# Will this change to a Trainium2 kernel pass its check?

The kernel runs 3 model parts in a row (unet, mamba780, pythia1b) on the 8 cores of one Trainium2 chip. It is written with Tile and Bass and kept as a source tree under src/, which a build step joins into one file. The check builds it, runs it in the instruction-level simulator with the race detector on, and compares the outputs with a reference. The source before the change passes.

## The change

~~~diff
--- a/src/mamba/plan.py
+++ b/src/mamba/plan.py
@@ -6,7 +6,7 @@
 KC = CHUNKS + EXTRA
 PLAN = pack("CONST", 4096, [("tri", (P, 128), F32), ("ones_f", (P, 128), F32), ("mask4", (P, 512), BF), ("mask_f", (P, 512), F32)])
 PLAN += pack("MW", 0, [("win", (P, KC, WIDTH), BF)])
-PLAN += pack("CONST", 1632, [("tri_bf", (P, 128), BF), ("dah", (P, 18), BF), ("dal", (P, 18), BF)])
+PLAN += pack("CONST", 1632, [("tri_bf", (P, 128), BF), ("dah", (P, 18), BF), ("dal", (P, 18), BF), ("gT24", (P, 3, 24), BF)])
 PLAN += pack("MO", 0, [("wom", (P, 24, OUT), BF)])
 PLAN += pack("UG", 0, [("G", (P, 24, 384), BF)])
 PLAN += pack("UA", 6400, [
@@ -17,7 +17,7 @@
     ("link", (P, 384), BF), ("put2", (P, 2, 128), BF), ("y1a", (P, 3, OUT_A), BF), ("y1b", (P, 3, OUT_B), BF), ("xb", (P, 3, OUT_B), BF),
     ("G24", (P, 24, 24), BF), ("ssg24", (24, 8), F32), ("y24", (24, OUT), BF), ("x24", (24, OUT), BF)])
 PLAN += pack("MA", 0, [("sq", (P, CHUNKS, 384), BF)])
-PLAN += pack("MA", 0, [("sz", (P, 3, MINE), BF), ("mg", (P, 3, MINE), BF), ("gT", (P, 3, 384), BF), ("gT24", (P, 3, 24), BF), ("sqj", (P, MINE), BF)])
+PLAN += pack("MA", 0, [("sz", (P, 3, MINE), BF), ("mg", (P, 3, MINE), BF), ("gT", (P, 3, 384), BF), ("sqj", (P, MINE), BF)])
 PLAN += pack("MA", 7680, [("Rb", (P, 384), F32), ("uS", (P, 5, 392), BF), ("valT", (P, 3, 384), BF), ("putT", (P, 384), BF), ("getT", (P, 384), BF)])
 PLAN += pack("MA", 16992, [
     ("dg", (P, 20, 128), BF), ("dskip", (P, 3, 128), BF), ("mvrow", (17, 128), BF), ("trow", (4, 640), BF), ("brow3", (1, 18), BF),
--- a/src/pythia/attention.py
+++ b/src/pythia/attention.py
@@ -1,13 +1,12 @@
 from src.common.kernel import ACT, ALU, AXIS, BF
 from src.common.stream import RING, TURN, ring
-from src.pythia.config import HEAD, PAST, TOK
+from src.pythia.config import PAST, SCALE, TOK
 from src.pythia.plan import L_VP
 def scores(k, bank_t, bank):
-    s, pe, v, ap, dv = k.sb, k.pe, k.dve, k.sem("pa.pe"), k.sem("pa.dv")
-    qk = s["qk"]
-    v.wait_ge(k.sem("pq.dv"), 4)
-    v.tensor_tensor(s["prod"][:], qk[:, 0], qk[:, 1], ALU.mult).then_inc(dv, 1)
-    pe.wait_ge(k.sem("pq.dv"), 4)
+    s, pe, v, ap, dv, qk = k.sb, k.pe, k.dve, k.sem("pa.pe"), k.sem("pa.dv"), k.sb["qk"]
+    v.wait_ge(k.sem("pq.dv"), 3)
+    v.scalar_tensor_tensor(s["prod"][:], qk[:, 0], SCALE, qk[:, 1], ALU.mult, ALU.mult).then_inc(dv, 1)
+    pe.wait_ge(k.sem("pq.dv"), 3)
     pe.wait_ge(k.sem("pk.ac"), 6)
     for b in range(TOK):
         for m in range(2):
@@ -25,29 +24,39 @@
     v.wait_ge(ap, 2)
     v.tensor_reduce(mx[:, 0:1], bank[0:TOK, 0 : PAST + 1], AXIS.X, ALU.max, negate=True).then_inc(dv, 1)
     a.wait_ge(dv, 3)
-    a.activation(s["pe1"][:], bank[0:TOK, 0 : PAST + 1], ACT.Exp, bias=mx[:, 0:1], accum_out=mx[:, 1:2]).then_inc(k.sem("pa.ac"), 1)
+    a.activation(s["pe1"][:, 0 : PAST + 1], bank[0:TOK, 0 : PAST + 1], ACT.Exp, bias=mx[:, 0:1], accum_out=mx[:, 1:2]).then_inc(k.sem("pa.ac"), 1)
     v.wait_ge(k.sem("pa.ac"), 1)
     v.reciprocal(mx[:, 2:3], mx[:, 1:2]).then_inc(dv, 1)
     v.wait_ge(dv, 4)
-    v.tensor_scalar(s["pn"][:, 0 : PAST + 1], s["pe1"][:], mx[:, 2:3], None, ALU.mult).then_inc(dv, 1)
-    v.tensor_scalar(s["dg24"][:], s["eye"][0:TOK, 0:TOK], s["pe1"][:, PAST : PAST + 1], mx[:, 2:3], ALU.mult, ALU.mult).then_inc(dv, 1)
-def mix(k, bank_p, bank):
+    eye = s["eye"][0:TOK, 0:TOK]
+    v.tensor_scalar(s["dg2"][:, 0], eye, mx[:, 2:3], None, ALU.mult).then_inc(dv, 1)
+    v.scalar_tensor_tensor(s["dg2"][:, 1], eye, mx[:, 2:3], s["pe1"][:, PAST : PAST + 1].to_broadcast([TOK, TOK]), ALU.mult, ALU.mult).then_inc(dv, 1)
+def turn(k, bank_p, bank_d):
     s, pe, v, ap, dv = k.sb, k.pe, k.dve, k.sem("pa.pe"), k.sem("pa.dv")
-    pe.wait_ge(dv, 5)
-    pe.transpose(bank_p[:].bitcast(BF)[:, 0:TOK], s["pn"][:, 0:PAST], s["eye_bf"][0:TOK, 0:TOK]).then_inc(ap, 1)
+    pe.wait_ge(k.sem("pa.ac"), 1)
+    pe.transpose(bank_p[:].bitcast(BF)[:, 0:TOK], s["pe1"][:, 0:PAST], s["eye_bf"][0:TOK, 0:TOK]).then_inc(ap, 1)
     v.wait_ge(ap, 3)
     v.tensor_copy(s["pT"][:], bank_p[:].bitcast(BF)[:, 0:TOK]).then_inc(dv, 1)
     pe.wait_ge(dv, 6)
-    pe.wait_ge(k.sem("pq.ac"), 1)
-    for m in range(2):
-        pe.matmul(bank[:, TOK * m : TOK * m + TOK], s["vn"][:, 128 * m : 128 * m + 128], s["dg24"][:], start=(m == 0), stop=False, skip_group_check=True)
+    pe.matmul(bank_d[:, 0 : 2 * TOK], s["ones_f"][0:TOK, :], s["dg2"][:].rearrange("p i t -> p (i t)")).then_inc(ap, 1)
+    v.wait_ge(ap, 4)
+    v.tensor_copy(s["rp"][:].rearrange("p i t -> p (i t)"), bank_d[:, 0 : 2 * TOK]).then_inc(dv, 1)
+    v.wait_ge(dv, 8)
+    v.wait_ge(k.sem("pq.dv"), 4)
+    v.tensor_tensor(s["vT"][:], s["vT"][:], s["rp"][:, 1].unsqueeze(1).to_broadcast([128, 2, TOK]), ALU.mult).then_inc(dv, 1)
+def mix(k, bank):
+    s, pe, v, ap, dv = k.sb, k.pe, k.dve, k.sem("pa.pe"), k.sem("pa.dv")
     pe.wait_ge(dv, 7)
     pe.wait_ge(ring(k, L_VP), TURN * (L_VP // RING + 1))
     for m in range(2):
         for b in range(TOK):
             mm = pe.matmul(bank[:, TOK * m + b : TOK * m + b + 1], s["vp"][:, b, 128 * m : 128 * m + 128], s["pT"][:, b : b + 1],
-                           start=False, stop=(m * b == TOK - 1), skip_group_check=True)
+                           start=(m + b == 0), stop=(m * b == TOK - 1), skip_group_check=True)
     mm.then_inc(ap, 1)
-    v.wait_ge(ap, 4)
-    v.tensor_copy(s["mixT"][:].rearrange("p m t -> p (m t)"), bank[:, 0 : 2 * TOK]).then_inc(dv, 1)
+    v.wait_ge(ap, 5)
+    v.wait_ge(dv, 9)
+    src = bank[:, 0 : 2 * TOK].rearrange("p (m t) -> p m t", m=2)
+    v.tensor_tensor(s["prod"][:], src, s["rp"][:, 0].unsqueeze(1).to_broadcast([128, 2, TOK]), ALU.mult).then_inc(dv, 1)
+    v.wait_ge(dv, 10)
+    v.tensor_tensor(s["mixT"][:], s["prod"][:], s["vT"][:], ALU.add).then_inc(dv, 1)
 
--- a/src/pythia/config.py
+++ b/src/pythia/config.py
@@ -10,7 +10,7 @@
 SHARD |= {f"pythia1b_{x}": (EIGHT, None) for x in ("w_o", "w_down")}
 SHARD |= {f"pythia1b_{x}": (EIGHT,) for x in ("b_q", "b_k", "b_v", "b_o", "b_up", "b_down")}
 SHARD |= {f"pythia1b_{x}": (None, EIGHT, None, None) for x in ("k_past", "v_past")}
-ROWS = (("g_a", 16), ("b_a", 16), ("g_m", 16), ("b_m", 16), ("b_q", 2), ("b_k", 2), ("b_up", 8), ("b_o", 2), ("b_down", 2))
-G_A, B_A, G_M, B_M, B_Q, B_K, B_UP, B_O, B_DOWN, COS, SIN = 0, 16, 32, 48, 64, 66, 68, 76, 78, 80, 81
-NROWS = 82
+ROWS = (("g_a", 16), ("b_a", 16), ("g_m", 16), ("b_m", 16), ("b_q", 2), ("b_k", 2), ("b_up", 8), ("b_o", 2), ("b_down", 2), ("b_v", 2))
+G_A, B_A, G_M, B_M, B_Q, B_K, B_UP, B_O, B_DOWN, B_V, COS, SIN = 0, 16, 32, 48, 64, 66, 68, 76, 78, 80, 82, 83
+NROWS = 84
 
--- a/src/pythia/ffn.py
+++ b/src/pythia/ffn.py
@@ -2,15 +2,16 @@
 from src.common.stream import RING, TURN, ring
 from src.pythia.config import B_UP, CHUNKS, TOK, UP
 from src.pythia.plan import L_UP0, L_UP1
-def up(k, bank):
+def up(k, bank, blocks):
     s, pe = k.sb, k.pe
     pe.wait_ge(k.sem("pn.m"), 4)
     for load in (L_UP0, L_UP1):
         pe.wait_ge(ring(k, load), TURN * (load // RING + 1))
-    for j in range(UP):
+    for j in blocks:
         for ch in range(CHUNKS):
             mm = pe.matmul(bank[:, TOK * j : TOK * j + TOK], s["wup"][:, ch, 128 * j : 128 * j + 128], s["hm"][:, ch], start=(ch == 0), stop=(ch == 15))
-    mm.then_inc(k.sem("pf.pe"), 1)
+    if UP - 1 in blocks:
+        mm.then_inc(k.sem("pf.pe"), 1)
 def gelu(k, bank):
     s, v, a = k.sb, k.dve, k.act
     v.wait_ge(k.sem("pf.pe"), 1)
--- a/src/pythia/norm.py
+++ b/src/pythia/norm.py
@@ -1,10 +1,12 @@
 from src.common.kernel import ALU, BF
-from src.pythia.config import B_A, B_M, CHUNKS, EPS, G_A, G_M, OWN, TOK
+from src.pythia.config import CHUNKS, EPS, OWN, TOK
 def statistics(k):
     s, v, dv, st = k.sb, k.dve, k.sem("pn.dv"), k.sb["lnst"]
     v.wait_ge(k.sem("mo.r"), 32)
-    for i in range(4):
-        v.bn_stats(st[:, 6 * i : 6 * i + 6], s["xrow"][:, 512 * (i % 3) : 512 * (i % 3) + 512]).then_inc(dv, 1)
+    for i in range(3):
+        v.bn_stats(st[:, 6 * i : 6 * i + 6], s["xrow"][:, 512 * i : 512 * i + 512]).then_inc(dv, 1)
+    v.wait_ge(dv, 1)
+    v.tensor_copy(st[:, 18:24], st[:, 0:6]).then_inc(dv, 1)
     v.wait_ge(dv, 4)
     v.bn_aggr(s["lnmv"][:], st[:]).then_inc(dv, 1)
     v.wait_ge(dv, 5)
@@ -13,29 +15,26 @@
     k.pool.tensor_tensor(s["lnr"][:], s["lnr"][:], s["neghalf"][0:TOK, 0:1], ALU.pow).then_inc(k.sem("pn.pool"), 1)
     v.wait_ge(k.sem("pn.pool"), 1)
     v.tensor_scalar(s["xh"][:], s["xrow"][:], s["lnmv"][:, 0:1], s["lnr"][:, 0:1], ALU.subtract, ALU.mult).then_inc(dv, 1)
-def turn(k, bank_x, bank_h):
-    s, pe, a, tp, ac = k.sb, k.pe, k.act, k.sem("pn.pe"), k.sem("pn.ac")
-    eye = s["eye_bf"][0:TOK, 0:TOK]
-    for src, bank, sem, value in (("xrow", bank_x, "mo.r", 32), ("xh", bank_h, "pn.dv", 7)):
-        pe.wait_ge(k.sem(sem), value)
-        for ch in range(OWN):
-            mm = pe.transpose(bank[:].bitcast(BF)[:, TOK * ch : TOK * ch + TOK], s[src][:, 128 * ch : 128 * ch + 128], eye)
-        mm.then_inc(tp, 1)
-    bx, bh = (b[:].bitcast(BF)[:, 0 : TOK * OWN].rearrange("p (c t) -> p c t", t=TOK) for b in (bank_x, bank_h))
-    a.wait_ge(tp, 1)
-    a.copy(s["xT"][:, 0:OWN], bx).then_inc(ac, 1)
-    a.copy(s["xT"][:, OWN:CHUNKS], bx[:, 0 : CHUNKS - OWN]).then_inc(ac, 1)
-    a.wait_ge(tp, 2)
-    a.copy(s["xhT"][:], bh).then_inc(ac, 1)
-def affine(k):
-    s = k.sb
-    for eng, out, tmp, gain, bias, sem in ((k.dve, "ha", "pt1", G_A, B_A, "pn.h"), (k.pool, "hm", "pt2", G_M, B_M, "pn.m")):
-        h, t, done = s[out], s[tmp], k.sem(sem)
-        eng.wait_ge(k.sem("pn.ac"), 3)
-        for n, (a, b) in enumerate(((0, OWN), (OWN, CHUNKS))):
-            shape = [128, b - a, TOK]
-            g, c = (s["pcol"][:, x + a : x + b].unsqueeze(2).to_broadcast(shape) for x in (gain, bias))
-            eng.tensor_tensor(t[:, a:b], s["xhT"][:, 0 : b - a], g, ALU.mult).then_inc(done, 1)
-            eng.wait_ge(done, 2 * n + 1)
-            eng.tensor_tensor(h[:, a:b], t[:, a:b], c, ALU.add).then_inc(done, 1)
+def turn(k, src, bank, sem, value):
+    k.pe.wait_ge(k.sem(sem), value)
+    for ch in range(OWN):
+        mm = k.pe.transpose(bank[:].bitcast(BF)[:, TOK * ch : TOK * ch + TOK], k.sb[src][:, 128 * ch : 128 * ch + 128], k.sb["eye_bf"][0:TOK, 0:TOK])
+    mm.then_inc(k.sem("pn.pe"), 1)
+def chunks(bank):
+    return bank[:].bitcast(BF)[:, 0 : TOK * OWN].rearrange("p (c t) -> p c t", t=TOK)
+def affine(k, i, out, bank):
+    s, v, done = k.sb, k.dve, k.sem(("pn.h", "pn.m")[i])
+    x, t, h = chunks(bank), s["pt1"], s[out]
+    v.wait_ge(k.sem("pg.dv"), 4)
+    v.wait_ge(k.sem("pn.pe"), 1)
+    if i:
+        v.wait_ge(k.sem("pn.h"), 4)
+    for n, (a, b) in enumerate(((0, OWN), (OWN, CHUNKS))):
+        v.tensor_tensor(t[:, a:b], x[:, 0 : b - a], s["pgain"][:, 2 * i, a:b], ALU.mult).then_inc(done, 1)
+        v.wait_ge(done, 2 * n + 1)
+        v.tensor_tensor(h[:, a:b], t[:, a:b], s["pgain"][:, 2 * i + 1, a:b], ALU.add).then_inc(done, 1)
+def residual(k, bank):
+    k.act.wait_ge(k.sem("pn.pe"), 2)
+    k.act.copy(k.sb["xT"][:, 0:OWN], chunks(bank))
+    k.act.copy(k.sb["xT"][:, OWN:CHUNKS], chunks(bank)[:, 0 : CHUNKS - OWN]).then_inc(k.sem("pn.ac"), 1)
 
--- a/src/pythia/output.py
+++ b/src/pythia/output.py
@@ -9,19 +9,20 @@
 def partial(k, bank):
     s, pe = k.sb, k.pe
     pe.wait_ge(k.sem("po.dv"), 1)
-    pe.wait_ge(k.sem("pn.ac"), 2)
+    pe.wait_ge(k.sem("pn.ac"), 1)
     pe.matmul(bank[:, 0 : TOK * CHUNKS], s["eye8"][:], s["xT"][:].rearrange("p c t -> p (c t)"), start=True, stop=False, skip_group_check=True)
-    for load in (L_DN0, L_DN1, L_PO):
+    pe.wait_ge(ring(k, L_PO), TURN * (L_PO // RING + 1))
+    pe.wait_ge(k.sem("pa.dv"), 11)
+    for o in range(CHUNKS):
+        for m in range(2):
+            pe.matmul(bank[:, TOK * o : TOK * o + TOK], s["pwo"][:, m, 128 * o : 128 * o + 128], s["mixT"][:, m], start=False, stop=False, skip_group_check=True)
+    for load in (L_DN0, L_DN1):
         pe.wait_ge(ring(k, load), TURN * (load // RING + 1))
     pe.wait_ge(k.sem("pf.ac"), 1)
     for o in range(CHUNKS):
         for j in range(UP):
-            pe.matmul(bank[:, TOK * o : TOK * o + TOK], s["wdown"][:, j, 128 * o : 128 * o + 128], s["hid"][:, j], start=False, stop=False, skip_group_check=True)
-    pe.wait_ge(k.sem("pa.dv"), 8)
-    for o in range(CHUNKS):
-        for m in range(2):
-            mm = pe.matmul(bank[:, TOK * o : TOK * o + TOK], s["pwo"][:, m, 128 * o : 128 * o + 128], s["mixT"][:, m], start=False,
-                           stop=(m == 1), skip_group_check=True)
+            mm = pe.matmul(bank[:, TOK * o : TOK * o + TOK], s["wdown"][:, j, 128 * o : 128 * o + 128], s["hid"][:, j], start=False,
+                           stop=(j == UP - 1), skip_group_check=True)
     mm.then_inc(k.sem("po.pe"), 1)
 def send(k, bank):
     s, v, p, dv = k.sb, k.dve, k.pool, k.sem("po.dv")
--- a/src/pythia/plan.py
+++ b/src/pythia/plan.py
@@ -7,12 +7,12 @@
 PLAN += pack("MA", 0, [("kp", (P, TOK, HEAD), BF)])
 PLAN += pack("UW", 0, [("wup", (P, CHUNKS, 128 * UP), BF)])
 PLAN += [("wdown", (P, UP, 2048), BF, "MW", 0), ("pwo", (P, 2, 2048), BF, "MW", 32768)]
-PLAN += pack("SPARE", 4352, [("prow", (NROWS, 128), BF), ("bvrow", (1, HEAD), BF), ("pcol", (P, NROWS), F32), ("rot", (64, 64), BF)])
+PLAN += pack("SPARE", 4352, [("prow", (NROWS, 128), BF), ("pcol", (P, NROWS), F32), ("rot", (64, 64), BF)])
 PLAN += pack("UA", 2560, [("xrow", (TOK, 128 * OWN), BF)])
 PLAN += pack("UA", 6400, [
-    ("xh", (TOK, 128 * OWN), BF), ("xhT", (P, OWN, TOK), BF), ("xT", (P, CHUNKS, TOK), BF), ("ha", (P, CHUNKS, TOK), BF), ("hm", (P, CHUNKS, TOK), BF),
-    ("pt1", (P, CHUNKS, TOK), F32), ("pt2", (P, CHUNKS, TOK), F32), ("qk", (P, 2, 2, TOK), BF), ("prod", (P, 2, TOK), F32), ("vn", (TOK, HEAD), BF),
-    ("sS", (P, TOK), F32), ("pe1", (TOK, 129), F32), ("pn", (TOK, 130), BF), ("pT", (P, TOK), BF), ("dg24", (TOK, TOK), BF), ("mixT", (P, 2, TOK), BF),
+    ("xh", (TOK, 128 * OWN), BF), ("xT", (P, CHUNKS, TOK), BF), ("ha", (P, CHUNKS, TOK), BF), ("hm", (P, CHUNKS, TOK), BF), ("pgain", (P, 4, CHUNKS, TOK), BF),
+    ("pt1", (P, CHUNKS, TOK), BF), ("qk", (P, 2, 2, TOK), BF), ("vT", (P, 2, TOK), F32), ("prod", (P, 2, TOK), F32), ("sS", (P, TOK), F32),
+    ("pe1", (TOK, 130), BF), ("pT", (P, TOK), BF), ("dg2", (TOK, 2, TOK), F32), ("rp", (P, 2, TOK), F32), ("mixT", (P, 2, TOK), BF),
     ("upb", (P, UP, TOK), F32), ("hid", (P, UP, TOK), BF), ("eye8", (P, 128), BF)])
 PLAN += pack("MA", 7680, [("rv", (P, 8, 2 * TOK), F32), ("y2row", (TOK, 2048), BF), ("po", (P, CHUNKS, TOK), F32), ("ysl", (P, 2, TOK), F32),
                           ("y2s", (TOK, HEAD), BF), ("lnst", (TOK, 24), F32), ("lnmv", (TOK, 2), F32), ("lnr", (TOK, 1), F32), ("smx", (TOK, 4), F32)])
--- a/src/pythia/prep.py
+++ b/src/pythia/prep.py
@@ -1,8 +1,8 @@
-from src.common.kernel import ALU, BF
+from src.common.kernel import ACT, ALU, BF
 from src.common.stream import RING, TURN, ring
-from src.pythia.config import COS, NROWS, ROT, ROWS, SIN, TOK
+from src.pythia.config import CHUNKS, COS, NROWS, ROT, ROWS, SCALE, SIN, TOK
 from src.pythia.plan import L_KP
-NVEC = len(ROWS) + 5
+NVEC = len(ROWS) + 4
 def dmas(k):
     s, ld, ins = k.sb, k.sem("pp.ld"), k.ins
     at = 0
@@ -12,7 +12,6 @@
     for row, name in ((COS, "cos"), (SIN, "sin")):
         for half in (0, ROT):
             k.act.dma_start(out=s["prow"][row : row + 1, half : half + ROT], in_=ins[f"pythia1b_{name}"]).then_inc(ld, 16)
-    k.act.dma_start(out=s["bvrow"][:], in_=ins["pythia1b_b_v"].unsqueeze(0)).then_inc(ld, 16)
 def columns(k, bank):
     s, pe, v, dv = k.sb, k.pe, k.dve, k.sem("pp.dv")
     b, eye, rot = bank[:].bitcast(BF), s["eye"], s["rot"]
@@ -38,5 +37,9 @@
             mm = pe.transpose(bank[:, 128 * i : 128 * i + 128], s["kp"][:, b0 + i, 128 * m : 128 * m + 128], s["eye_bf"][:])
         mm.then_inc(kp, 1)
         a.wait_ge(kp, g + 1)
-        a.copy(s["kT"][:, m, b0 : b0 + 8].rearrange("p b s -> p (b s)"), bank).then_inc(ka, 1)
+        a.activation(s["kT"][:, m, b0 : b0 + 8].rearrange("p b s -> p (b s)"), bank, ACT.Copy, scale=SCALE).then_inc(ka, 1)
+def gains(k):
+    for i in range(4):
+        src = k.sb["pcol"][:, CHUNKS * i : CHUNKS * i + CHUNKS].unsqueeze(2).to_broadcast([128, CHUNKS, TOK])
+        k.dve.tensor_copy(k.sb["pgain"][:, i], src).then_inc(k.sem("pg.dv"), 1)
 
--- a/src/pythia/qkv.py
+++ b/src/pythia/qkv.py
@@ -1,36 +1,29 @@
 from src.common.kernel import ALU
 from src.common.stream import RING, TURN, ring
-from src.pythia.config import B_K, B_Q, CHUNKS, HEAD, ROT, SCALE, TOK
+from src.pythia.config import B_K, B_Q, B_V, CHUNKS, ROT, TOK
 from src.pythia.plan import L_K, L_Q, L_V
-def project(k, bank, bank_v):
-    s, pe, qp = k.sb, k.pe, k.sem("pq.pe")
+WEIGHTS = (("pwq", L_Q), ("pwk", L_K), ("pwv", L_V))
+def project(k, i, bank):
+    s, pe = k.sb, k.pe
+    w, load = WEIGHTS[i]
     pe.wait_ge(k.sem("pn.h"), 4)
-    for i, (w, load) in enumerate((("pwq", L_Q), ("pwk", L_K))):
-        pe.wait_ge(ring(k, load), TURN * (load // RING + 1))
-        for m in range(2):
-            at = TOK * (2 * i + m)
-            for ch in range(CHUNKS):
-                mm = pe.matmul(bank[i][:, TOK * m : TOK * m + TOK], s[w][:, ch, 128 * m : 128 * m + 128], s["ha"][:, ch], start=(ch == 0), stop=(ch == 15))
-        mm.then_inc(qp, 1)
-    pe.wait_ge(ring(k, L_V), TURN * (L_V // RING + 1))
-    for ch in range(CHUNKS):
-        pe.matmul(bank_v[0:TOK, 0:HEAD], s["ha"][:, ch], s["pwv"][:, ch], start=(ch == 0), stop=False)
-    pe.matmul(bank_v[0:TOK, 0:HEAD], s["ones_bf"][0:1, 0:TOK], s["bvrow"][:], start=False, stop=True).then_inc(qp, 1)
-def finish(k, bank, bank_v, bank_r):
-    s, v, pe, a, qp, dv = k.sb, k.dve, k.pe, k.act, k.sem("pq.pe"), k.sem("pq.dv")
+    pe.wait_ge(ring(k, load), TURN * (load // RING + 1))
+    for m in range(2):
+        for ch in range(CHUNKS):
+            mm = pe.matmul(bank[:, TOK * m : TOK * m + TOK], s[w][:, ch, 128 * m : 128 * m + 128], s["ha"][:, ch], start=(ch == 0), stop=(ch == 15))
+    mm.then_inc(k.sem("pq.pe"), 1)
+def finish(k, banks, bank_r):
+    s, v, pe, qp, dv = k.sb, k.dve, k.pe, k.sem("pq.pe"), k.sem("pq.dv")
     qk = s["qk"]
-    for i, col in enumerate((B_Q, B_K)):
+    def biased(out, i, col):
         v.wait_ge(qp, 1 + i)
         bias = s["pcol"][:, col : col + 2].unsqueeze(2).to_broadcast([128, 2, TOK])
-        src = bank[i][:, 0 : 2 * TOK].rearrange("p (m t) -> p m t", m=2)
-        v.tensor_tensor(qk[:, i], src, bias, ALU.add).then_inc(dv, 1)
-        if i == 0:
-            v.wait_ge(dv, 1)
-            v.tensor_scalar(qk[:, 0], qk[:, 0], SCALE, None, ALU.mult).then_inc(dv, 1)
-    pe.wait_ge(dv, 3)
+        return v.tensor_tensor(out, banks[i][:, 0 : 2 * TOK].rearrange("p (m t) -> p m t", m=2), bias, ALU.add)
+    biased(qk[:, 0], 0, B_Q).then_inc(dv, 1)
+    biased(qk[:, 1], 1, B_K).then_inc(dv, 1)
+    pe.wait_ge(dv, 2)
     pe.matmul(bank_r[0 : 2 * ROT, 0 : 2 * TOK], s["rot"][:], qk[0 : 2 * ROT, :, 0, :]).then_inc(qp, 1)
     v.wait_ge(qp, 4)
     v.tensor_copy(qk[0 : 2 * ROT, :, 0, :], bank_r[0 : 2 * ROT, 0 : 2 * TOK].rearrange("p (i t) -> p i t", i=2)).then_inc(dv, 1)
-    a.wait_ge(qp, 3)
-    a.copy(s["vn"][:], bank_v[0:TOK, 0:HEAD]).then_inc(k.sem("pq.ac"), 1)
+    biased(s["vT"][:], 2, B_V).then_inc(dv, 1)
 
--- a/src/schedule.py
+++ b/src/schedule.py
@@ -106,6 +106,7 @@
     k.pe.wait_ge(k.sem("mg.out"), 1)
     m_output.last24(k, b[4])
     m_output.hand_over(k)
+    p_prep.gains(k)
     gate.send(k)
     k.sp.wait_ge(k.sem("mo.r"), 32)
     stream.issue(k, pythia.L_DN1, weights[2:])
@@ -113,25 +114,31 @@
     on_rank0_wait(k, "un.rows", got)
 def pythia_layer(k, y1):
     b = k.ps
+    load_table(k, EXP)
     p_output.begin(k)
     p_norm.statistics(k)
-    p_norm.turn(k, b[0], b[3])
-    p_norm.affine(k)
-    p_qkv.project(k, (b[1], b[2]), b[6])
-    p_qkv.finish(k, (b[1], b[2]), b[6], b[0])
-    load_table(k, EXP)
-    p_attention.scores(k, b[3], b[5])
-    ffn.up(k, b[4])
+    p_norm.turn(k, "xh", b[3], "pn.dv", 7)
+    p_norm.affine(k, 0, "ha", b[3])
+    p_norm.affine(k, 1, "hm", b[3])
+    for i, bank in enumerate((b[1], b[2], b[6])):
+        p_qkv.project(k, i, bank)
+    p_qkv.finish(k, (b[1], b[2], b[6]), b[0])
+    p_attention.scores(k, b[4], b[5])
     p_attention.softmax(k, b[5])
+    ffn.up(k, b[7], range(0, 4))
+    p_attention.turn(k, b[0], b[3])
+    p_attention.mix(k, b[1])
+    ffn.up(k, b[7], range(4, 8))
     load_table(k, GELU)
-    ffn.gelu(k, b[4])
-    p_attention.mix(k, b[1], b[2])
-    p_output.partial(k, b[7])
+    ffn.gelu(k, b[7])
+    p_norm.turn(k, "xrow", b[4], "mo.r", 32)
+    p_norm.residual(k, b[4])
+    p_output.partial(k, b[6])
+    p_output.send(k, b[6])
     for c, bank in ((2, b[4]), (1, b[5]), (0, b[3])):
-        k.pe.wait_ge(k.sem("pf.dv"), 1)
+        k.pe.wait_ge(k.sem("pn.ac"), 1)
         m_output.project(k, c, bank)
     got = m_output.rows(k, y1)
-    p_output.send(k, b[7])
     on_rank0_wait(k, "mo.rows", got)
     k.sp.wait_ge(k.sem("mo.own"), 32)
 def store(k, i, rows):
~~~

## Review

Nothing has been printed yet beyond the change itself. In what order does the unchanged schedule in src/schedule.py issue the Mamba tail and the Pythia layer?

~~~text
$ cat -n src/schedule.py | sed -n '60,139p'
60	    decay.steps(k, b[0])
61	    m_conv.pad(k)
62	    m_conv.scale(k, 2)
63	    decay.cumulate(k, b[0])
64	    for x in range(2):
65	        m_conv.scale(k, x)
66	    for g, m in ((0, 1), (1, 2)):
67	        decay.fades(k, g, (b[7], b[0])[g % 2])
68	        proj.channels(k, b[3 + m], 384 + 128 * m)
69	    for x in (3, 4):
70	        m_conv.scale(k, x)
71	    for g, tiles in ((2, (0, 1)), (3, (2,)), (4, (3, 4))):
72	        decay.fades(k, g, (b[7], b[0])[g % 2])
73	        for x in tiles:
74	            m_conv.taps(k, x)
75	    load_table(k, SILU)
76	    for x in range(5):
77	        m_conv.activate(k, x)
78	    proj.gate(k, b[6], 2, "mn.dv", 2)
79	    ssd.link(k, b[7])
80	    ssd.turn(k)
81	    proj.gate(k, b[1], 1, "mc.ac", 1)
82	    m_output.residual24(k, b[0])
83	    m_output.residual(k, b[3])
84	    weights = pythia.last(k)
85	    ssd.values(k)
86	    proj.gate(k, b[2], 0, "mc.ac", 2)
87	    k.sp.wait_ge(k.sem("mo.xp"), 1)
88	    k.sp.wait_ge(k.sem("mj.pe"), 9)
89	    stream.issue(k, pythia.L_PO, weights[0:2])
90	    gate.silu(k, 2, b[6])
91	    ssd.states(k, b[7], b[0])
92	    for i, bank in ((1, b[1]), (0, b[2])):
93	        gate.silu(k, i, bank)
94	    ssd.inside(k, 2, b[4])
95	    ssd.carried(k, 2, b[7])
96	    gate.gate(k, 2, b[4])
97	    ssd.inside(k, 1, b[5])
98	    ssd.carried_pe(k, 1, b[0])
99	    ssd.inside(k, 0, b[3])
100	    gate.turn(k, 2, b[6])
101	    ssd.carried_dve(k, 1, b[0])
102	    gate.send24(k)
103	    for c, bank, out in ((1, b[5], b[1]), (0, b[3], b[2])):
104	        gate.gate(k, c, bank)
105	        gate.turn(k, c, out)
106	    k.pe.wait_ge(k.sem("mg.out"), 1)
107	    m_output.last24(k, b[4])
108	    m_output.hand_over(k)
109	    gate.send(k)
110	    k.sp.wait_ge(k.sem("mo.r"), 32)
111	    stream.issue(k, pythia.L_DN1, weights[2:])
112	    k.sp.wait_ge(k.sem("un.own"), 16)
113	    on_rank0_wait(k, "un.rows", got)
114	def pythia_layer(k, y1):
115	    b = k.ps
116	    p_output.begin(k)
117	    p_norm.statistics(k)
118	    p_norm.turn(k, b[0], b[3])
119	    p_norm.affine(k)
120	    p_qkv.project(k, (b[1], b[2]), b[6])
121	    p_qkv.finish(k, (b[1], b[2]), b[6], b[0])
122	    load_table(k, EXP)
123	    p_attention.scores(k, b[3], b[5])
124	    ffn.up(k, b[4])
125	    p_attention.softmax(k, b[5])
126	    load_table(k, GELU)
127	    ffn.gelu(k, b[4])
128	    p_attention.mix(k, b[1], b[2])
129	    p_output.partial(k, b[7])
130	    for c, bank in ((2, b[4]), (1, b[5]), (0, b[3])):
131	        k.pe.wait_ge(k.sem("pf.dv"), 1)
132	        m_output.project(k, c, bank)
133	    got = m_output.rows(k, y1)
134	    p_output.send(k, b[7])
135	    on_rank0_wait(k, "mo.rows", got)
136	    k.sp.wait_ge(k.sem("mo.own"), 32)
137	def store(k, i, rows):
138	    with k.tc.If(k.nc.sync.partition_id() == 0):
139	        k.nc.sync.dma_start(out=k.outs[i], in_=rows[:, :])
~~~

Those lines showed the order of calls (gate.send at 109, Pythia from 114), and the diff shows the packed UA list starting at 6400. Which tiles of src/mamba/plan.py share UA, MA and CONST with the new pgain, the moved gT24 and the Pythia tiles?

~~~text
$ cat -n src/mamba/plan.py | sed -n '1,61p'
1	from concourse import bass
2	from src.common.arena import pack
3	from src.common.kernel import BF, F32, P
4	from src.mamba.config import BC, CHUNKS, DT, EXTRA, MINE, OUT, OUT_A, OUT_B, U, WIDTH, Z
5	from src.unet.plan import LOADS as UNET_LOADS
6	KC = CHUNKS + EXTRA
7	PLAN = pack("CONST", 4096, [("tri", (P, 128), F32), ("ones_f", (P, 128), F32), ("mask4", (P, 512), BF), ("mask_f", (P, 512), F32)])
8	PLAN += pack("MW", 0, [("win", (P, KC, WIDTH), BF)])
9	PLAN += pack("CONST", 1632, [("tri_bf", (P, 128), BF), ("dah", (P, 18), BF), ("dal", (P, 18), BF)])
10	PLAN += pack("MO", 0, [("wom", (P, 24, OUT), BF)])
11	PLAN += pack("UG", 0, [("G", (P, 24, 384), BF)])
12	PLAN += pack("UA", 6400, [
13	    ("E", (P, 18, 128), BF), ("vald", (P, 3, MINE), BF), ("vald2", (P, 2, MINE), BF), ("S1", (P, MINE), BF), ("S2", (P, MINE), BF),
14	    ("ysum", (P, 2, MINE), F32)])
15	PLAN += pack("UA", 19456, [("wcol", (P, 10), BF), ("sel", (P, 4, OUT_B), BF)])
16	PLAN += pack("UG", 18432, [
17	    ("link", (P, 384), BF), ("put2", (P, 2, 128), BF), ("y1a", (P, 3, OUT_A), BF), ("y1b", (P, 3, OUT_B), BF), ("xb", (P, 3, OUT_B), BF),
18	    ("G24", (P, 24, 24), BF), ("ssg24", (24, 8), F32), ("y24", (24, OUT), BF), ("x24", (24, OUT), BF)])
19	PLAN += pack("MA", 0, [("sq", (P, CHUNKS, 384), BF)])
20	PLAN += pack("MA", 0, [("sz", (P, 3, MINE), BF), ("mg", (P, 3, MINE), BF), ("gT", (P, 3, 384), BF), ("gT24", (P, 3, 24), BF), ("sqj", (P, MINE), BF)])
21	PLAN += pack("MA", 7680, [("Rb", (P, 384), F32), ("uS", (P, 5, 392), BF), ("valT", (P, 3, 384), BF), ("putT", (P, 384), BF), ("getT", (P, 384), BF)])
22	PLAN += pack("MA", 16992, [
23	    ("dg", (P, 20, 128), BF), ("dskip", (P, 3, 128), BF), ("mvrow", (17, 128), BF), ("trow", (4, 640), BF), ("brow3", (1, 18), BF),
24	    ("gcol", (P, 17), F32), ("tapc", (P, 20), F32), ("b18", (P, 18), F32), ("skc", (P, 3), F32), ("rst", (P, 3), F32),
25	    ("dx", (P, 18), F32), ("dl", (P, 18), F32), ("dt", (P, 18), F32), ("da", (P, 18), F32), ("na", (P, 6), F32), ("nrl", (P, 18), F32),
26	    ("tot", (P, 18), F32), ("er", (P, 18), F32), ("de", (P, 18), F32), ("et", (P, 18), F32), ("ssq", (P, 3), F32),
27	    ("ssg", (P, 8, 3), F32), ("rs", (P, 3), F32), ("rs24", (24, 1), F32), ("selx", (P, 4, OUT_B), F32)])
28	EARLY = UNET_LOADS
29	FIRST = EARLY + 1
30	L_Z, L_ZX, L_U, L_UX, L_BC, L_BCX, L_DT, L_DTX, L_O = range(FIRST, FIRST + 9)
31	LOADS = FIRST + 9
32	def _rows(dst, src):
33	    by = src.rearrange("(r q) n -> r q n", q=160)
34	    return [(dst[:, 0:8], src.rearrange("(r q) n -> q r n", q=160)[0:128])] + [(dst[:, 8 + h], by[:, 128 + h : 160 : 2]) for h in range(2)]
35	def _extra(dst, src):
36	    last = src[1408:1440].rearrange("(c h) n -> c h n", h=2)
37	    return [(dst[:, 10], src[1280:1408]), (dst[0:96, 11], src[1440:1536]), (dst[0:16, 12:14], last)]
38	def loads(k):
39	    win, w = k.sb["win"], {x: k.ins[f"mamba780_w_{x}"] for x in ("z", "u", "dt")}
40	    mine = w["u"][:, bass.ds(k.rank(k.sp) * MINE, MINE)]
41	    out = []
42	    for at, n, src in ((Z, MINE, w["z"]), (U, MINE, mine), (BC, 256, w["u"][:, 3072:3328]), (DT, 6, w["dt"])):
43	        out += [_rows(win[:, :, at : at + n], src[0:1280]), _extra(win[:, :, at : at + n], src)]
44	    return out
45	def output_loads(k):
46	    w, rank = k.sb["wom"], k.rank(k.sp)
47	    by = k.ins["mamba780_w_o"].rearrange("(k p) n -> p k n", p=128)
48	    a, b = by[:, :, bass.ds(rank * OUT_A, OUT_A)], by[:, :, bass.ds(rank * OUT_B + 1280, OUT_B)]
49	    return [[(w[:, 0:12, 0:OUT_A], a[:, 0:12]), (w[:, 12:24, 0:OUT_A], a[:, 12:24]), (w[:, :, OUT_A:OUT], b)]]
50	def vectors(k):
51	    s, ins = k.sb, {x: k.ins[f"mamba780_{x}"] for x in ("g_a", "taps", "dt_bias", "a_log", "skip", "g_o")}
52	    g, r = ins["g_a"], s["mvrow"]
53	    by = g[0:1280].rearrange("(r q) -> r q", q=160)
54	    out = [(r[0:8, :], by[:, 0:128], False)]
55	    out += [(r[8 + h : 9 + h, :].rearrange("o (r c) -> o r c", r=8), by[:, 128 + h : 160 : 2].unsqueeze(0), True) for h in range(2)]
56	    out += [(r[10:11, :], g[1280:1408].unsqueeze(0), False), (r[11:12, 0:96], g[1440:1536].unsqueeze(0), False)]
57	    out += [(r[12 + h : 13 + h, 0:16], g[1408 + h : 1440 : 2].unsqueeze(0), True) for h in range(2)]
58	    out += [(r[14:17, :], ins["g_o"].rearrange("(m p) -> m p", p=128), False)]
59	    mine = ins["taps"][:, bass.ds(k.rank(k.act) * MINE, MINE)]
60	    out += [(s["trow"][:, 0:384], mine, False), (s["trow"][:, 384:640], ins["taps"][:, 3072:3328], False)]
61	    return out + [(s["brow3"][:, 6 * i : 6 * i + 6], ins[x].unsqueeze(0), False) for i, x in enumerate(("dt_bias", "a_log", "skip"))]
~~~

The allocator itself is still unread. How does pack in src/common/arena.py round offsets and align each tile, and how are region sizes set?

~~~text
$ cat -n src/common/arena.py | sed -n '1,35p'
1	from contextlib import contextmanager
2	from src.common.kernel import BF, F32, P
3	BASE, END = 16512, 229344
4	SIZES = dict(CONST=8192, UW=33280, UG=23040, UA=19968, MO=9216, PK=49152, MA=27648, MW=28928, YT=7680, SPARE=5600)
5	START, _at = {}, BASE
6	for _name, _size in SIZES.items():
7	    START[_name] = _at
8	    _at += _size
9	assert _at <= END, _at
10	def pack(region, byte, tensors):
11	    rows = []
12	    for name, shape, dtype in tensors:
13	        size = 2 if dtype == BF else 4
14	        for n in shape[1:]:
15	            size *= n
16	        rows.append((name, shape, dtype, region, byte))
17	        byte += (size + 31) // 32 * 32
18	    assert byte <= SIZES[region], (region, name, byte)
19	    return rows
20	def place(k, plan):
21	    for name, shape, dtype, region, byte in plan:
22	        k.sb[name] = k.nc.alloc_sbuf_tensor_at(name, list(shape), dtype, offset=START[region] + byte)
23	def banks(k):
24	    for i in range(8):
25	        k.ps[i] = k.nc.alloc_psum_tensor(f"bank{i}", [P, 512], F32)
26	@contextmanager
27	def section(k, name, dram=()):
28	    k.sb.touched, k.ps.touched, done = frozenset(), frozenset(), {}
29	    with k.tc.tile_critical(name=name, done=done):
30	        yield
31	        fins = {k.sem(f"{name}.{e}"): eng for e, eng in (("pe", k.pe), ("act", k.act), ("dve", k.dve), ("pool", k.pool), ("sp", k.sp))}
32	        tiles = [t[:] for t in (*(k.sb[n] for n in sorted(k.sb.touched)), *(k.ps[i] for i in sorted(k.ps.touched)), *dram)]
33	        for fin, eng in fins.items():
34	            eng.nop().then_inc(fin, 1)
35	            done[(fin, 1)] = tiles
~~~

The two files showed pack rounding each tile to 32 bytes: with 2-byte pgain, its UA bytes 11776 to 14848 lie over vald and vald2, and gT24 goes to CONST 2016 to 2176. Open hazards: these overlaps, pp.ld counts, PSUM reuse, queue order. In which section and order do Pythia's early steps stand in src/schedule.py?

~~~text
$ cat -n src/schedule.py | sed -n '1,60p'
1	from src.common import arena, stream
2	from src.common.exchange import PIECES, arrival, on_rank0_wait, sends_done
3	from src.common.kernel import BF
4	from src.common.tables import EXP, GELU, SILU, load_table
5	from src.mamba import conv as m_conv, decay, gate, norm, output as m_output, plan as mamba, prep, proj, ssd
6	from src.pythia import attention as p_attention, ffn, norm as p_norm, output as p_output, plan as pythia, prep as p_prep, qkv as p_qkv
7	from src.unet import attention, conv, load, output, plan as unet
8	def after_gather(k, n):
9	    k.sp.wait_ge(arrival(k, n, "B"), 16 * (n // 2 + 1))
10	def unet_layer(k):
11	    load.dmas(k)
12	    weights = unet.loads(k)
13	    stream.issue(k, 0, weights[0 : unet.L_Q])
14	    load.turn(k)
15	    prep.columns_begin(k)
16	    conv.block1(k)
17	    load.vectors(k)
18	    prep.dmas(k)
19	    p_prep.dmas(k)
20	    conv.convolve1(k)
21	    after_gather(k, 0)
22	    stream.issue(k, unet.L_Q, weights[unet.L_Q :])
23	    stream.issue(k, pythia.L_KP, pythia.early(k))
24	    conv.block2(k)
25	    prep.columns(k, k.ps[7])
26	    prep.diagonals(k)
27	    k.pe.wait_ge(k.sem("un.h"), 2)
28	    p_prep.columns(k, k.ps[1])
29	    after_gather(k, 1)
30	    stream.issue(k, mamba.FIRST, mamba.loads(k))
31	    conv.convolve2(k)
32	    conv.block3(k)
33	    prep.gains(k, range(0, 5))
34	    k.pe.wait_ge(k.sem("pp.dv"), 1)
35	    p_prep.keys(k, (k.ps[0], k.ps[1]))
36	    k.pe.wait_ge(k.sem("pk.ac"), 6)
37	    after_gather(k, 2)
38	    stream.issue(k, mamba.L_O, mamba.output_loads(k))
39	    stream.issue(k, pythia.L_Q, pythia.resident(k))
40	    attention.run(k)
41	    conv.send(k, 3, "gB", 256)
42	    prep.gains(k, range(5, 10))
43	    prep.repeats(k)
44	    output.project(k)
45	def mamba_layer(k, y0):
46	    b = k.ps
47	    after_gather(k, 4)
48	    stream.issue(k, pythia.L_UP0, pythia.up(k, 0))
49	    stream.issue(k, pythia.L_UP1, pythia.up(k, 1))
50	    output.turn_rows(k)
51	    norm.squares(k)
52	    proj.begin(k)
53	    got = output.send_rows(k, y0)
54	    proj.dt(k, b[0])
55	    proj.channels(k, b[3], 384)
56	    norm.sums(k, b[7])
57	    for x in range(2):
58	        proj.channels(k, b[1 + x], 768 + 128 * x)
59	    norm.spread(k, b[6])
60	    decay.steps(k, b[0])
~~~

The CONST and UA regions have earlier occupants in the plan of the first layer. Which tiles of src/unet/plan.py lie in CONST near bytes 2016 to 2176 and in UA near pgain?

~~~text
$ cat -n src/unet/plan.py | sed -n '1,75p'
1	from concourse import bass
2	from src.common.kernel import BF, F32, P
3	from src.unet.config import CHUNKS, MINE, PITCH
4	PLAN = [
5	    ("eye", (P, 128), F32, "CONST", 0),
6	    ("groups", (P, 512), BF, "CONST", 512),
7	    ("groups_f", (P, 512), F32, "UA", 14944),
8	    ("eye_bf", (P, 128), BF, "CONST", 2560),
9	    ("ones_bf", (P, 128), BF, "CONST", 2816),
10	    ("wc1", (P, CHUNKS, 3, MINE), BF, "UW", 0),
11	    ("wc2", (P, CHUNKS, 3, MINE), BF, "UW", 9600),
12	    ("wq", (P, CHUNKS, 192), BF, "UW", 19200),
13	    ("wk", (P, CHUNKS, 192), BF, "UW", 23040),
14	    ("wv", (P, CHUNKS, MINE), BF, "UW", 26880),
15	    ("wo", (P, CHUNKS, MINE), BF, "UW", 30080),
16	    ("gA", (P, CHUNKS, PITCH), BF, "UG", 0),
17	    ("gB", (P, CHUNKS, PITCH), BF, "UG", 11520),
18	    ("xt", (P, 4, MINE), BF, "UA", 0),
19	    ("x0", (P, 512), BF, "UA", 1280),
20	    ("x1", (P, 128), BF, "UA", 2304),
21	    ("xn0", (P, 512), F32, "UA", 2560),
22	    ("xn1", (P, 128), F32, "UA", 4608),
23	    ("h0", (P, 512), BF, "UA", 5120),
24	    ("h1", (P, 128), BF, "UA", 6144),
25	    ("vrow", (16, MINE), BF, "UA", 6400),
26	    ("vrow4", (16, 128), BF, "UA", 6720),
27	    ("vec", (P, 11, 2), F32, "UA", 6976),
28	    ("gn_st", (P, 12), F32, "UA", 7072),
29	    ("gn_mv", (P, 4), F32, "UA", 7136),
30	    ("gn_gm", (P, 4), F32, "UA", 7168),
31	    ("gn_hi", (P, 4), BF, "CONST", 1536),
32	    ("gn_lo", (P, 4), BF, "CONST", 1568),
33	    ("gn_ms", (P, 2), F32, "CONST", 1600),
34	    ("gn_sc", (P, 2), F32, "UA", 7200),
35	    ("gn_bi", (P, 2), F32, "UA", 7232),
36	    ("brow", (4, 128), BF, "UA", 7264),
37	    ("brv", (1, MINE), BF, "UA", 7520),
38	    ("bcol", (P, 4), F32, "UA", 7840),
39	    ("bvb", (P, MINE), F32, "UA", 7872),
40	    ("q0", (P, 512), BF, "UA", 8512),
41	    ("k0", (P, 512), BF, "UA", 9536),
42	    ("qs", (P, 256), BF, "UA", 10560),
43	    ("ks", (P, 512), BF, "UA", 11072),
44	    ("v0", (P, 4, MINE), BF, "UA", 12096),
45	    ("negm", (P, 3, 4), BF, "UA", 13376),
46	    ("mrow", (P, 512), BF, "UA", 13408),
47	    ("mrowc", (P, 256), BF, "UA", 14432),
48	    ("rec0", (P, 512), F32, "UA", 14944),
49	    ("rec1", (P, 128), F32, "UA", 16992),
50	    ("inv64", (P, 128), BF, "CONST", 3072),
51	    ("neghalf", (P, 128), F32, "CONST", 3456),
52	    ("pt", (P, 2, 4, 512), BF, "UG", 0),
53	    ("ptc", (P, 4, 512), BF, "MA", 12288),
54	    ("yT", (P, CHUNKS, 384), BF, "YT", 0),
55	]
56	L_C1, L_C2, L_Q, L_QS, L_K, L_KS, L_V, L_VS, L_O = 0, 3, 6, 7, 8, 9, 10, 11, 12
57	LOADS = 13
58	def _rows(dst, src):
59	    by = src.rearrange("(r q) n -> r q n", q=160)
60	    return [(dst[:, 0:8], src.rearrange("(r q) n -> q r n", q=160)[0:128])] + [(dst[:, 8 + h], by[:, 128 + h : 160 : 2]) for h in range(2)]
61	def loads(k):
62	    s, w = k.sb, {x: k.ins[f"unet_w_{x}"] for x in ("c1", "c2", "q", "k", "v", "o")}
63	    odd = k.rank(k.sp) % 2
64	    out = [_rows(s[f"w{c}"][:, :, j], w[c][j]) for c in ("c1", "c2") for j in range(3)]
65	    for x in "qk":
66	        out.append(_rows(s[f"w{x}"][:, :, 0:128], w[x][:, bass.ds(odd * 192, 128)]))
67	        out.append(_rows(s[f"w{x}"][:, :, 128:192], w[x][:, 128:192]))
68	    out.append(_rows(s["wv"][:, :, 0:128], w["v"][:, bass.ds(odd * 192, 128)]))
69	    out.append(_rows(s["wv"][:, :, 128:160], w["v"][:, bass.ds(odd * 32 + 128, 32)]))
70	    by = w["o"].rearrange("(k q) n -> q k n", q=320)
71	    last = w["o"].rearrange("(k q) n -> k q n", q=320)[:, 128:192].rearrange("k (x h) n -> k x (h n)", h=2)
72	    wo = s["wo"]
73	    out.append([(wo[:, 0:8:2], by[0:128]), (wo[:, 1:8:2], by[192:320]), (wo[:, 8:10].rearrange("p h n -> p (h n)"), last)])
74	    assert len(out) == LOADS
75	    return out
~~~

The bytes of pgain were held by vald and vald2, whose readers are likely in the state-space steps. Which engines in src/mamba/ssd.py write and read vald and vald2, and on which semaphores?

~~~text
$ cat -n src/mamba/ssd.py | sed -n '1,77p'
1	from src.common.kernel import ALU, BF
2	from src.mamba.config import HEAD, HEADS, MINE
3	def heads(ap):
4	    return ap.rearrange("p (h e) -> p h e", h=HEADS)
5	def over(col, c, n):
6	    return col[:, HEADS * c : HEADS * c + HEADS].unsqueeze(2).to_broadcast([128, HEADS, n])
7	def link(k, bank):
8	    s, pe, a, v = k.sb, k.pe, k.act, k.dve
9	    pe.wait_ge(k.sem("mc.ac"), 2)
10	    for c in range(3):
11	        t = slice(128 * c, 128 * c + 128)
12	        mm = pe.matmul(bank[:, t], s["putT"][:, t], s["getT"][:, t])
13	    mm.then_inc(k.sem("ms.pe"), 1)
14	    a.wait_ge(k.sem("ms.pe"), 1)
15	    a.copy(s["link"][:], bank[:, 0:384]).then_inc(k.sem("ms.ac"), 1)
16	    v.wait_ge(k.sem("ms.ac"), 1)
17	    for c in range(3):
18	        v.wait_ge(k.sem("mf.ac"), 6 * c + 6)
19	        e = s["E"][:, 6 * c : 6 * c + 6]
20	        v.tensor_tensor(e, e, s["link"][:, 128 * c : 128 * c + 128].unsqueeze(1).to_broadcast([128, HEADS, 128]), ALU.mult).then_inc(k.sem("ms.dv"), 1)
21	def turn(k):
22	    s, pe, sp = k.sb, k.pe, k.sem("ms.pe")
23	    b4, b5, eye = k.ps[4][:].bitcast(BF), k.ps[5][:].bitcast(BF), s["eye_bf"]
24	    pe.wait_ge(k.sem("mc.ac"), 5)
25	    for c in range(3):
26	        for m in range(3):
27	            dst = (b4[:, 512 * c : 512 * c + 384] if c < 2 else b5[:, 0:384])[:, 128 * m : 128 * m + 128]
28	            mm = pe.transpose(dst, s["valT"][:, m, 128 * c : 128 * c + 128], eye[:])
29	        if c == 1:
30	            mm.then_inc(sp, 1)
31	    for c in range(2):
32	        mm = pe.transpose(b5[:, 512 + 128 * c : 640 + 128 * c], s["putT"][:, 128 * c : 128 * c + 128], eye[:])
33	    mm.then_inc(sp, 1)
34	def values(k):
35	    s, v, a, sp, dv = k.sb, k.dve, k.act, k.sem("ms.pe"), k.sem("ms.dv")
36	    b4, b5 = k.ps[4][:].bitcast(BF), k.ps[5][:].bitcast(BF)
37	    a.wait_ge(sp, 3)
38	    a.copy(s["put2"][:].rearrange("p c n -> p (c n)"), b5[:, 512:768]).then_inc(k.sem("ms.ac"), 1)
39	    v.wait_ge(sp, 2)
40	    for c in range(2):
41	        v.tensor_tensor(heads(s["vald"][:, c]), heads(b4[:, 512 * c : 512 * c + 384]), over(s["dt"], c, HEAD), ALU.mult).then_inc(dv, 1)
42	    v.wait_ge(k.sem("md.ac"), 7)
43	    for c in range(2):
44	        v.wait_ge(dv, 4 + c)
45	        v.tensor_tensor(heads(s["vald2"][:, c]), heads(s["vald"][:, c]), over(s["de"], c, HEAD), ALU.mult).then_inc(dv, 1)
46	    v.wait_ge(k.sem("ms.ac"), 2)
47	    v.tensor_tensor(heads(s["vald"][:, 2]), heads(b5[:, 0:384]), over(s["dt"], 2, HEAD), ALU.mult).then_inc(dv, 1)
48	def states(k, bank1, bank2):
49	    s, pe, v, sp, dv = k.sb, k.pe, k.dve, k.sem("ms.pe"), k.sem("ms.dv")
50	    pe.wait_ge(dv, 7)
51	    pe.wait_ge(k.sem("ms.ac"), 2)
52	    for c, bank in enumerate((bank1, bank2)):
53	        pe.matmul(bank[:, 0:MINE], s["put2"][:, c], s["vald2"][:, c]).then_inc(sp, 1)
54	    v.wait_ge(sp, 4)
55	    v.tensor_copy(s["S1"][:], bank1[:, 0:MINE]).then_inc(dv, 1)
56	    v.tensor_tensor(heads(s["Rb"][:]), heads(bank1[:, 0:MINE]), over(s["et"], 1, HEAD), ALU.mult).then_inc(dv, 1)
57	    v.wait_ge(sp, 5)
58	    v.wait_ge(dv, 10)
59	    v.tensor_tensor(s["S2"][:], s["Rb"][:], bank2[:, 0:MINE], ALU.add).then_inc(dv, 1)
60	def inside(k, c, bank):
61	    s, pe = k.sb, k.pe
62	    pe.wait_ge(k.sem("ms.dv"), 8)
63	    for m in range(3):
64	        pe.matmul(bank[:, 128 * m : 128 * m + 128], s["valT"][:, m, 128 * c : 128 * c + 128], s["dskip"][:, m], start=(m == 0), stop=False, skip_group_check=True)
65	    for h in range(HEADS):
66	        mm = pe.matmul(bank[:, HEAD * h : HEAD * h + HEAD], s["E"][:, 6 * c + h], s["vald"][:, c, HEAD * h : HEAD * h + HEAD],
67	                       start=False, stop=(h == HEADS - 1), skip_group_check=True)
68	    mm.then_inc(k.sem("ms.pe"), 1)
69	def carried_pe(k, c, bank):
70	    k.pe.wait_ge(k.sem("ms.dv"), 11)
71	    k.pe.matmul(bank[:, 0:MINE], k.sb["getT"][:, 128 * c : 128 * c + 128], k.sb["S2" if c == 2 else "S1"][:]).then_inc(k.sem("ms.pe"), 1)
72	def carried_dve(k, c, bank):
73	    k.dve.wait_ge(k.sem("ms.pe"), 11 - 2 * c)
74	    k.dve.tensor_tensor(heads(k.sb["ysum"][:, c - 1]), heads(bank[:, 0:MINE]), over(k.sb["er"], c, HEAD), ALU.mult).then_inc(k.sem("ms.dv"), 1)
75	def carried(k, c, bank):
76	    carried_pe(k, c, bank)
77	    carried_dve(k, c, bank)
~~~

The schedule places gains after hand_over of src/mamba/output.py. Which waits stand on the vector engine and on PE in last24, hand_over, project and rows?

~~~text
$ cat -n src/mamba/output.py | sed -n '1,75p'
1	from src.common.exchange import to_rank0
2	from src.common.kernel import ALU, AXIS, BF
3	from src.common.stream import RING, TURN, ring
4	from src.mamba.config import EPS, INNER, OUT, OUT_A, OUT_B
5	from src.mamba.plan import L_O
6	PICK = (0, 1, 8, 9)
7	def residual(k, bank):
8	    s, pe = k.sb, k.pe
9	    for c in range(3):
10	        for i, ch in enumerate(PICK):
11	            mm = pe.matmul(bank[:, OUT_B * c : OUT_B * c + OUT_B], s["yT"][:, ch, 128 * c : 128 * c + 128], s["sel"][:, i], start=(i == 0), stop=(i == 3))
12	    mm.then_inc(k.sem("mo.xp"), 1)
13	    k.dve.wait_ge(k.sem("mo.xp"), 1)
14	    k.dve.tensor_copy(s["xb"][:].rearrange("p c n -> p (c n)"), bank[:, 0 : 3 * OUT_B]).then_inc(k.sem("mo.x"), 1)
15	def residual24(k, bank):
16	    s, pe, b, eye = k.sb, k.pe, bank[:].bitcast(BF), k.sb["eye_bf"]
17	    pe.transpose(b[0:24, 0:128], s["x0"][:, 360:384], eye[:])
18	    pe.transpose(b[0:24, 128:160], s["x1"][64:96, 104:128], eye[64:96, 64:96])
19	    for i, ch in enumerate(PICK):
20	        mm = pe.matmul(bank[0:24, 128 : 128 + OUT_B], s["yT"][:, ch, 360:384], s["sel"][:, i], start=(i == 0), stop=(i == 3))
21	    mm.then_inc(k.sem("mo.pe24"), 1)
22	    v = k.dve
23	    v.wait_ge(k.sem("mo.pe24"), 1)
24	    v.tensor_copy(s["x24"][:, 0:OUT_A], b[0:24, 0:OUT_A])
25	    v.tensor_copy(s["x24"][:, OUT_A:OUT], bank[0:24, 128 : 128 + OUT_B]).then_inc(k.sem("mo.dv24"), 1)
26	def scale(k, out, sums, dv, value, pool):
27	    v = k.dve
28	    v.tensor_reduce(out, sums, AXIS.X, ALU.add).then_inc(dv, 1)
29	    v.wait_ge(dv, value - 1)
30	    v.tensor_scalar(out, out, 1.0 / INNER, EPS, ALU.mult, ALU.add).then_inc(dv, 1)
31	    k.pool.wait_ge(dv, value)
32	    k.pool.tensor_tensor(out, out, k.sb["neghalf"][0 : out.shape[0], 0:1], ALU.pow).then_inc(pool, 1)
33	def last24(k, bank):
34	    s, pe, v = k.sb, k.pe, k.dve
35	    pe.wait_ge(ring(k, L_O), TURN * (L_O // RING + 1))
36	    pe.wait_ge(k.sem("mg.r24"), 32)
37	    for kk in range(24):
38	        mm = pe.matmul(bank[0:24, 0:OUT], s["G24"][:, kk], s["wom"][:, kk], start=(kk == 0), stop=(kk == 23))
39	    mm.then_inc(k.sem("mo.pe24"), 1)
40	    v.wait_ge(k.sem("mg.r24"), 32)
41	    scale(k, s["rs24"][:], s["ssg24"][:], k.sem("mo.dv24"), 3, k.sem("mo.pool24"))
42	    v.wait_ge(k.sem("mo.pool24"), 1)
43	    v.wait_ge(k.sem("mo.pe24"), 2)
44	    v.scalar_tensor_tensor(s["y24"][:], bank[0:24, 0:OUT], s["rs24"][:], s["x24"][:], ALU.mult, ALU.add).then_inc(k.sem("mo.dv24"), 1)
45	def hand_over(k):
46	    p, x, y = k.pool, k.sb["xrow"], k.sb["y24"]
47	    p.wait_ge(k.sem("mo.dv24"), 4)
48	    how = dict(remote_sem=k.sem("mo.r"), local_sem=k.sem("mg.l"), repeat="R p c -> S p (R c)")
49	    p.remote_dma_broadcast_einops(x[:, 0 : 8 * OUT_A], y[:, 0:OUT_A], **how)
50	    p.remote_dma_broadcast_einops(x[:, 8 * OUT_A :], y[:, OUT_A:OUT], **how)
51	def project(k, c, bank):
52	    s, pe, v, n = k.sb, k.pe, k.dve, 3 - c
53	    pe.wait_ge(k.sem("mg.r"), 32)
54	    for kk in range(24):
55	        mm = pe.matmul(bank[:, 0:OUT], s["G"][:, kk, 128 * c : 128 * c + 128], s["wom"][:, kk], start=(kk == 0), stop=(kk == 23))
56	    mm.then_inc(k.sem("mo.pe"), 1)
57	    v.wait_ge(k.sem("mg.r"), 32)
58	    rs = s["rs"][:, c : c + 1]
59	    scale(k, rs, s["ssg"][:, :, c], k.sem("mo.dv"), 2 * n, k.sem("mo.pool"))
60	    v.wait_ge(k.sem("mo.x"), 1)
61	    v.wait_ge(k.sem("mo.pool"), n)
62	    v.wait_ge(k.sem("mo.pe"), n)
63	    v.scalar_tensor_tensor(s["y1a"][:, c], bank[:, 0:OUT_A], rs, s["xt"][:, c], ALU.mult, ALU.add)
64	    v.scalar_tensor_tensor(s["y1b"][:, c], bank[:, OUT_A:OUT], rs, s["xb"][:, c], ALU.mult, ALU.add).then_inc(k.sem("mo.y"), 1)
65	def rows(k, dram):
66	    a, b = k.sb["y1a"][:], k.sb["y1b"][:]
67	    out = dram.rearrange("(i p) c -> p i c", p=128)
68	    first = 8 * OUT_A
69	    def moves(r):
70	        return [(out[:, :, OUT_A * r : OUT_A * r + OUT_A], a), (out[:, :, first + OUT_B * r : first + OUT_B * r + OUT_B], b)]
71	    k.pool.wait_ge(k.sem("mo.y"), 3)
72	    k.sp.wait_ge(k.sem("mo.y"), 3)
73	    for dst, src in moves(0):
74	        k.sp.dma_start(out=dst, in_=src).then_inc(k.sem("mo.own"), 16)
75	    return to_rank0(k, moves, "mo.rows")
~~~

The gate steps stand on both sides of gains in the schedule. Which engine of src/mamba/gate.py writes and reads gT24, and what does the vector engine wait for before gains?

~~~text
$ cat -n src/mamba/gate.py | sed -n '1,48p'
1	from src.common.kernel import ACT, ALU, BF
2	from src.mamba.config import MINE
3	def silu(k, c, bank):
4	    k.act.wait_ge(k.sem("mj.pe"), 9 - c)
5	    k.act.activation(k.sb["sz"][:, c], bank[:, 0:MINE], ACT.Silu, scale=k.sb["rst"][:, c : c + 1]).then_inc(k.sem("mg.ac"), 1)
6	def gate(k, c, bank):
7	    s, v, a = k.sb, k.dve, k.act
8	    v.wait_ge(k.sem("ms.pe"), 10 - 2 * c)
9	    v.wait_ge(k.sem("mg.ac"), 3 - c)
10	    y = bank[:, 0:MINE]
11	    if c:
12	        v.wait_ge(k.sem("ms.dv"), 14 - c)
13	        v.tensor_tensor(s["ysum"][:, c - 1], y, s["ysum"][:, c - 1], ALU.add).then_inc(k.sem("mg.dv"), 1)
14	        v.wait_ge(k.sem("mg.dv"), 3 - c)
15	        y = s["ysum"][:, c - 1]
16	    v.tensor_tensor(s["mg"][:, c], y, s["sz"][:, c], ALU.mult).then_inc(k.sem("mg.out"), 1)
17	    a.wait_ge(k.sem("mg.out"), 3 - c)
18	    if c < 2:
19	        a.wait_ge(k.sem("mg.sq"), 2 - c)
20	    a.activation(s["sqj"][:], s["mg"][:, c], ACT.Square, accum_out=s["ssq"][:, c : c + 1]).then_inc(k.sem("mg.sq"), 1)
21	def turn(k, c, bank):
22	    s, pe, v, n = k.sb, k.pe, k.dve, 3 - c
23	    b = bank[:].bitcast(BF)
24	    pe.wait_ge(k.sem("mg.out"), n)
25	    for m in range(3):
26	        mm = pe.transpose(b[:, 128 * m : 128 * m + 128], s["mg"][:, c, 128 * m : 128 * m + 128], s["eye_bf"][:])
27	    mm.then_inc(k.sem("mg.pe"), 1)
28	    v.wait_ge(k.sem("mg.pe"), n)
29	    src = b[:, 0:384].rearrange("p (m t) -> p m t", m=3)
30	    gain = s["gcol"][:, 14:17].unsqueeze(2)
31	    if c == 2:
32	        v.tensor_tensor(s["gT24"][:], src[:, :, 104:128], gain.to_broadcast([128, 3, 24]), ALU.mult).then_inc(k.sem("mg.t"), 1)
33	    v.tensor_tensor(s["gT"][:, :, 128 * c : 128 * c + 128], src, gain.to_broadcast([128, 3, 128]), ALU.mult).then_inc(k.sem("mg.t"), 1)
34	def send24(k):
35	    s, p = k.sb, k.pool
36	    how = dict(remote_sem=k.sem("mg.r24"), local_sem=k.sem("mg.l"))
37	    p.wait_ge(k.sem("mg.sq"), 1)
38	    p.remote_dma_broadcast_einops(s["ssg24"][:].unsqueeze(2), s["ssq"][104:128, 2:3], repeat="R p i -> S p R i", **how)
39	    p.wait_ge(k.sem("mg.t"), 1)
40	    dst = s["G24"][:].rearrange("p (r m) t -> p r (m t)", r=8)
41	    p.remote_dma_broadcast_einops(dst, s["gT24"][:].rearrange("p m t -> p (m t)"), repeat="R p f -> S p R f", **how)
42	def send(k):
43	    s, p = k.sb, k.pool
44	    how = dict(remote_sem=k.sem("mg.r"), local_sem=k.sem("mg.l"))
45	    p.wait_ge(k.sem("mg.t"), 4)
46	    p.wait_ge(k.sem("mg.sq"), 3)
47	    p.remote_dma_broadcast_einops(s["ssg"][:], s["ssq"][:], repeat="R p i -> S p R i", **how)
48	    p.remote_dma_broadcast_einops(s["G"][:], s["gT"][:], repeat="R p m t -> S p (R m) t", **how)
~~~

The lines showed the vector engine waiting for ms.pe 10 at gate.py 8 with c=0, past each read of vald, vald2 and S1 in inside, states and carried_pe, so pgain's overwrite is ordered behind them. In attention.py, which waits, banks and semaphore counts surround scores and softmax in the lines the change keeps?

~~~text
$ cat -n src/pythia/attention.py | sed -n '1,52p'
1	from src.common.kernel import ACT, ALU, AXIS, BF
2	from src.common.stream import RING, TURN, ring
3	from src.pythia.config import HEAD, PAST, TOK
4	from src.pythia.plan import L_VP
5	def scores(k, bank_t, bank):
6	    s, pe, v, ap, dv = k.sb, k.pe, k.dve, k.sem("pa.pe"), k.sem("pa.dv")
7	    qk = s["qk"]
8	    v.wait_ge(k.sem("pq.dv"), 4)
9	    v.tensor_tensor(s["prod"][:], qk[:, 0], qk[:, 1], ALU.mult).then_inc(dv, 1)
10	    pe.wait_ge(k.sem("pq.dv"), 4)
11	    pe.wait_ge(k.sem("pk.ac"), 6)
12	    for b in range(TOK):
13	        for m in range(2):
14	            mm = pe.matmul(bank_t[:, b : b + 1], s["kT"][:, m, b], qk[:, 0, m, b : b + 1], start=(b + m == 0), stop=(b == TOK - 1 and m == 1), skip_group_check=True)
15	    mm.then_inc(ap, 1)
16	    v.wait_ge(ap, 1)
17	    v.tensor_copy(s["sS"][:], bank_t[:, 0:TOK]).then_inc(dv, 1)
18	    pe.wait_ge(dv, 1)
19	    for m in range(2):
20	        pe.matmul(bank[0:TOK, PAST : PAST + 1], s["prod"][:, m], s["ones_f"][:, 0:1], start=(m == 0), stop=(m == 1))
21	    pe.wait_ge(dv, 2)
22	    pe.transpose(bank[0:TOK, 0:PAST], s["sS"][:], s["eye"][:]).then_inc(ap, 1)
23	def softmax(k, bank):
24	    s, v, a, ap, dv, mx = k.sb, k.dve, k.act, k.sem("pa.pe"), k.sem("pa.dv"), k.sb["smx"]
25	    v.wait_ge(ap, 2)
26	    v.tensor_reduce(mx[:, 0:1], bank[0:TOK, 0 : PAST + 1], AXIS.X, ALU.max, negate=True).then_inc(dv, 1)
27	    a.wait_ge(dv, 3)
28	    a.activation(s["pe1"][:], bank[0:TOK, 0 : PAST + 1], ACT.Exp, bias=mx[:, 0:1], accum_out=mx[:, 1:2]).then_inc(k.sem("pa.ac"), 1)
29	    v.wait_ge(k.sem("pa.ac"), 1)
30	    v.reciprocal(mx[:, 2:3], mx[:, 1:2]).then_inc(dv, 1)
31	    v.wait_ge(dv, 4)
32	    v.tensor_scalar(s["pn"][:, 0 : PAST + 1], s["pe1"][:], mx[:, 2:3], None, ALU.mult).then_inc(dv, 1)
33	    v.tensor_scalar(s["dg24"][:], s["eye"][0:TOK, 0:TOK], s["pe1"][:, PAST : PAST + 1], mx[:, 2:3], ALU.mult, ALU.mult).then_inc(dv, 1)
34	def mix(k, bank_p, bank):
35	    s, pe, v, ap, dv = k.sb, k.pe, k.dve, k.sem("pa.pe"), k.sem("pa.dv")
36	    pe.wait_ge(dv, 5)
37	    pe.transpose(bank_p[:].bitcast(BF)[:, 0:TOK], s["pn"][:, 0:PAST], s["eye_bf"][0:TOK, 0:TOK]).then_inc(ap, 1)
38	    v.wait_ge(ap, 3)
39	    v.tensor_copy(s["pT"][:], bank_p[:].bitcast(BF)[:, 0:TOK]).then_inc(dv, 1)
40	    pe.wait_ge(dv, 6)
41	    pe.wait_ge(k.sem("pq.ac"), 1)
42	    for m in range(2):
43	        pe.matmul(bank[:, TOK * m : TOK * m + TOK], s["vn"][:, 128 * m : 128 * m + 128], s["dg24"][:], start=(m == 0), stop=False, skip_group_check=True)
44	    pe.wait_ge(dv, 7)
45	    pe.wait_ge(ring(k, L_VP), TURN * (L_VP // RING + 1))
46	    for m in range(2):
47	        for b in range(TOK):
48	            mm = pe.matmul(bank[:, TOK * m + b : TOK * m + b + 1], s["vp"][:, b, 128 * m : 128 * m + 128], s["pT"][:, b : b + 1],
49	                           start=False, stop=(m * b == TOK - 1), skip_group_check=True)
50	    mm.then_inc(ap, 1)
51	    v.wait_ge(ap, 4)
52	    v.tensor_copy(s["mixT"][:].rearrange("p m t -> p (m t)"), bank[:, 0 : 2 * TOK]).then_inc(dv, 1)
~~~

Before and after the change pa.dv stands at 1 for prod, 2 for sS, 3 for the maximum and 4 for the reciprocal, and the changed version's waits for 6 to 11 follow one vector order. Open: send now runs ahead of m_output.project. Which semaphores, remote targets and banks do begin, send and reduce of output.py use?

~~~text
$ cat -n src/pythia/output.py | sed -n '1,47p'
1	from src.common.kernel import ALU, AXIS
2	from src.common.stream import RING, TURN, ring
3	from src.pythia.config import B_DOWN, B_O, CHUNKS, HEAD, TOK, UP
4	from src.pythia.plan import L_DN0, L_DN1, L_PO
5	def begin(k):
6	    k.dve.tensor_scalar(k.sb["eye8"][:], k.sb["eye"][:], 0.125, None, ALU.mult).then_inc(k.sem("po.dv"), 1)
7	    b = k.sb["pcol"]
8	    k.dve.tensor_tensor(b[:, B_O : B_O + 2], b[:, B_O : B_O + 2], b[:, B_DOWN : B_DOWN + 2], ALU.add).then_inc(k.sem("po.dv"), 1)
9	def partial(k, bank):
10	    s, pe = k.sb, k.pe
11	    pe.wait_ge(k.sem("po.dv"), 1)
12	    pe.wait_ge(k.sem("pn.ac"), 2)
13	    pe.matmul(bank[:, 0 : TOK * CHUNKS], s["eye8"][:], s["xT"][:].rearrange("p c t -> p (c t)"), start=True, stop=False, skip_group_check=True)
14	    for load in (L_DN0, L_DN1, L_PO):
15	        pe.wait_ge(ring(k, load), TURN * (load // RING + 1))
16	    pe.wait_ge(k.sem("pf.ac"), 1)
17	    for o in range(CHUNKS):
18	        for j in range(UP):
19	            pe.matmul(bank[:, TOK * o : TOK * o + TOK], s["wdown"][:, j, 128 * o : 128 * o + 128], s["hid"][:, j], start=False, stop=False, skip_group_check=True)
20	    pe.wait_ge(k.sem("pa.dv"), 8)
21	    for o in range(CHUNKS):
22	        for m in range(2):
23	            mm = pe.matmul(bank[:, TOK * o : TOK * o + TOK], s["pwo"][:, m, 128 * o : 128 * o + 128], s["mixT"][:, m], start=False,
24	                           stop=(m == 1), skip_group_check=True)
25	    mm.then_inc(k.sem("po.pe"), 1)
26	def send(k, bank):
27	    s, v, p, dv = k.sb, k.dve, k.pool, k.sem("po.dv")
28	    v.wait_ge(k.sem("po.pe"), 1)
29	    v.tensor_copy(s["po"][:].rearrange("p c t -> p (c t)"), bank[:, 0 : TOK * CHUNKS]).then_inc(dv, 1)
30	    p.wait_ge(dv, 3)
31	    p.remote_dma_broadcast_einops(s["rv"][:], s["po"][:].rearrange("p c t -> p (c t)"), remote_sem=k.sem("po.r"), local_sem=k.sem("mg.l"),
32	                                  rearrange="R p (S f) -> S p R f")
33	def reduce(k, bank_y):
34	    s, pe, v, p, dv = k.sb, k.pe, k.dve, k.pool, k.sem("po.dv")
35	    v.wait_ge(k.sem("po.r"), 16)
36	    v.tensor_reduce(s["ysl"][:].rearrange("p m t -> p (m t)"), s["rv"][:].rearrange("p r f -> p f r"), AXIS.X, ALU.add).then_inc(dv, 1)
37	    v.wait_ge(dv, 4)
38	    bias = s["pcol"][:, B_O : B_O + 2].unsqueeze(2).to_broadcast([128, 2, TOK])
39	    v.tensor_tensor(s["ysl"][:], s["ysl"][:], bias, ALU.add).then_inc(dv, 1)
40	    pe.wait_ge(dv, 5)
41	    for m in range(2):
42	        mm = pe.transpose(bank_y[0:TOK, 128 * m : 128 * m + 128], s["ysl"][:, m], s["eye"][:])
43	    mm.then_inc(k.sem("po.pe"), 1)
44	    v.wait_ge(k.sem("po.pe"), 2)
45	    v.tensor_copy(s["y2s"][:], bank_y[0:TOK, 0:HEAD]).then_inc(dv, 1)
46	    p.wait_ge(dv, 6)
47	    p.remote_dma_broadcast_einops(s["y2row"][:], s["y2s"][:], remote_sem=k.sem("po.y"), local_sem=k.sem("mg.l"), repeat="R p c -> S p (R c)")
~~~

Output.py showed rv as the remote target counted by po.r, with bank reads on the vector engine. New hazard: an early rv at MA 7680 to 9216 may hit a peer still in Mamba; sqj now ends at 6912 plus 768, that is 7680. Which engines read or write Rb, uS, sq, sqj, lnst or rv in src?

~~~text
$ grep -rnE '"(Rb|uS|sq|sqj|rv|po|lnst|kp)"|"po\.r"|"mg\.l"' src
src/mamba/norm.py:7:    y, sq = k.sb["yT"], k.sb["sq"]
src/mamba/norm.py:21:            mm = pe.matmul(bank[:, i : i + 1], s["sq"][:, ch, 128 * i : 128 * i + 128], s["wcol"][:, ch : ch + 1], start=(ch == 0), stop=(ch == 9))
src/mamba/norm.py:34:    k.dve.tensor_copy(s["Rb"][:], bank[:, 0:384]).then_inc(k.sem("mn.dv"), 1)
src/mamba/output.py:48:    how = dict(remote_sem=k.sem("mo.r"), local_sem=k.sem("mg.l"), repeat="R p c -> S p (R c)")
src/mamba/gate.py:20:    a.activation(s["sqj"][:], s["mg"][:, c], ACT.Square, accum_out=s["ssq"][:, c : c + 1]).then_inc(k.sem("mg.sq"), 1)
src/mamba/gate.py:36:    how = dict(remote_sem=k.sem("mg.r24"), local_sem=k.sem("mg.l"))
src/mamba/gate.py:44:    how = dict(remote_sem=k.sem("mg.r"), local_sem=k.sem("mg.l"))
src/mamba/plan.py:19:PLAN += pack("MA", 0, [("sq", (P, CHUNKS, 384), BF)])
src/mamba/plan.py:20:PLAN += pack("MA", 0, [("sz", (P, 3, MINE), BF), ("mg", (P, 3, MINE), BF), ("gT", (P, 3, 384), BF), ("gT24", (P, 3, 24), BF), ("sqj", (P, MINE), BF)])
src/mamba/plan.py:21:PLAN += pack("MA", 7680, [("Rb", (P, 384), F32), ("uS", (P, 5, 392), BF), ("valT", (P, 3, 384), BF), ("putT", (P, 384), BF), ("getT", (P, 384), BF)])
src/mamba/conv.py:6:    k.dve.memset(k.sb["uS"][:, :, 0:LEFT], 0.0).then_inc(k.sem("mc.dv"), 1)
src/mamba/conv.py:11:    v.tensor_tensor(k.sb["uS"][:, x, LEFT : LEFT + 384], k.ps[1 + x][:, 0:384], k.sb["Rb"][:], ALU.mult).then_inc(k.sem("mc.dv"), 1)
src/mamba/conv.py:17:        mm = pe.matmul(k.ps[1 + x][:, 0:384], s["dg"][:, 4 * TAPS[x] + j], s["uS"][:, x, at : at + 384], start=(j == 0), stop=(j == 3))
src/mamba/ssd.py:56:    v.tensor_tensor(heads(s["Rb"][:]), heads(bank1[:, 0:MINE]), over(s["et"], 1, HEAD), ALU.mult).then_inc(dv, 1)
src/mamba/ssd.py:59:    v.tensor_tensor(s["S2"][:], s["Rb"][:], bank2[:, 0:MINE], ALU.add).then_inc(dv, 1)
src/pythia/norm.py:4:    s, v, dv, st = k.sb, k.dve, k.sem("pn.dv"), k.sb["lnst"]
src/pythia/output.py:29:    v.tensor_copy(s["po"][:].rearrange("p c t -> p (c t)"), bank[:, 0 : TOK * CHUNKS]).then_inc(dv, 1)
src/pythia/output.py:31:    p.remote_dma_broadcast_einops(s["rv"][:], s["po"][:].rearrange("p c t -> p (c t)"), remote_sem=k.sem("po.r"), local_sem=k.sem("mg.l"),
src/pythia/output.py:35:    v.wait_ge(k.sem("po.r"), 16)
src/pythia/output.py:36:    v.tensor_reduce(s["ysl"][:].rearrange("p m t -> p (m t)"), s["rv"][:].rearrange("p r f -> p f r"), AXIS.X, ALU.add).then_inc(dv, 1)
src/pythia/output.py:47:    p.remote_dma_broadcast_einops(s["y2row"][:], s["y2s"][:], remote_sem=k.sem("po.y"), local_sem=k.sem("mg.l"), repeat="R p c -> S p (R c)")
src/pythia/plan.py:7:PLAN += pack("MA", 0, [("kp", (P, TOK, HEAD), BF)])
src/pythia/plan.py:17:PLAN += pack("MA", 7680, [("rv", (P, 8, 2 * TOK), F32), ("y2row", (TOK, 2048), BF), ("po", (P, CHUNKS, TOK), F32), ("ysl", (P, 2, TOK), F32),
src/pythia/plan.py:18:                          ("y2s", (TOK, HEAD), BF), ("lnst", (TOK, 24), F32), ("lnmv", (TOK, 2), F32), ("lnr", (TOK, 1), F32), ("smx", (TOK, 4), F32)])
src/pythia/plan.py:27:    return [_thirds(k.sb["kp"], past, (0, 8, 16, 24))]
src/pythia/prep.py:38:            mm = pe.transpose(bank[:, 128 * i : 128 * i + 128], s["kp"][:, b0 + i, 128 * m : 128 * m + 128], s["eye_bf"][:])
src/schedule.py:159:        k.pool.wait_ge(k.sem("mg.l"), 16 * 8)
~~~

Rb is touched in conv.py, ssd.py and norm.py line 34 by the vector engine before mo.dv24 reaches 4, so hand_over orders it ahead of any rv; sqj ends at 7680. The lines read close the overlaps of pgain with vald and vald2 and of rv with Rb and sqj. Does the changed kernel pass the check?

## Verdict

1. The change keeps gains in pgain, turns v into vT, delays softmax division, folds SCALE into kT and prod, moves banks and sends earlier.
2. pgain (UA 11776 to 14848) covers part of vald and all of vald2. The vector engine waited for ms.pe 10 (gate.py 8, c=0) before gains, so PE's reads in ssd.py are over. gT24 at CONST 2016 to 2176 meets no listed tile.
3. Heaviest risk: a peer's rv at MA 7680 formerly came after mg.r 32; now mo.r 32 guards it. hand_over waits for mo.dv24 4, behind the vector accesses to Rb. ACT may still write sqj, but that tile now ends at 6912+768=7680. Closed.
4. b[6]: partial overwrites v sums after PE waits for pa.dv 7, behind the vT read in vector order. b[3] follows pn.m 4, then pa.dv 11. b[4] follows pa.dv 2, then pn.ac 1. b[1] follows pq.dv 3.
5. Counts: pp.ld is 10+4=14 loads as before; pa.dv runs to 11, pa.pe to 5.
6. Order: PE issues mix, later up blocks and the xrow turn before partial; ACT runs gelu before residual. No cycle appears.
7. bfloat16 pt1 and unnormalised pe1 add rounding, likely within tolerance. It likely passes.

Forecast: passes.

## The check

~~~text
tile_stack_unet_mamba780_pythia1b.py: 34 modules, 1662 lines
Relative error of output 0 in the simulator: 2.764e-03
Relative error of output 1 in the simulator: 4.465e-03
Relative error of output 2 in the simulator: 5.302e-03
1 passed
~~~

## What the pass rests on

The check passed, with relative errors up to 5.302e-03, so the moves of gT24 and sqj held in that run. The guard with the least slack is sqj ending at 7680, where rv of a peer begins. Do docs lines say whether the race detector orders remote writes against local accesses by semaphores?

~~~text
$ grep -rnE '[Rr]ace detect|RaceCondition|SemaphoreRace' docs
(library or docs, not printed)
~~~

This patch only returns gT24 to MA, so sqj spans 7072 to 7840 again. Does the detector report the rv of a peer against the square of sqj?

Moving gT24 to CONST lets sqj end at MA byte 7680, where rv starts. With gT24 back at 6912, sqj covers 7072 to 7840 and shares 160 bytes with rv. A peer sends rv once it has mo.r 32, which hand_over grants after mo.dv24 reaches 4. That chain does not wait for the later ACT squares into sqj, which mg.sq counts to 3, and the vector engine's wait for mg.r now comes after the send. A remote write and an ACT write then lack an order, so a data race should be reported.

~~~diff
--- a/src/mamba/plan.py
+++ b/src/mamba/plan.py
@@ -6,7 +6,7 @@
 KC = CHUNKS + EXTRA
 PLAN = pack("CONST", 4096, [("tri", (P, 128), F32), ("ones_f", (P, 128), F32), ("mask4", (P, 512), BF), ("mask_f", (P, 512), F32)])
 PLAN += pack("MW", 0, [("win", (P, KC, WIDTH), BF)])
-PLAN += pack("CONST", 1632, [("tri_bf", (P, 128), BF), ("dah", (P, 18), BF), ("dal", (P, 18), BF), ("gT24", (P, 3, 24), BF)])
+PLAN += pack("CONST", 1632, [("tri_bf", (P, 128), BF), ("dah", (P, 18), BF), ("dal", (P, 18), BF)])
 PLAN += pack("MO", 0, [("wom", (P, 24, OUT), BF)])
 PLAN += pack("UG", 0, [("G", (P, 24, 384), BF)])
 PLAN += pack("UA", 6400, [
@@ -17,7 +17,7 @@
     ("link", (P, 384), BF), ("put2", (P, 2, 128), BF), ("y1a", (P, 3, OUT_A), BF), ("y1b", (P, 3, OUT_B), BF), ("xb", (P, 3, OUT_B), BF),
     ("G24", (P, 24, 24), BF), ("ssg24", (24, 8), F32), ("y24", (24, OUT), BF), ("x24", (24, OUT), BF)])
 PLAN += pack("MA", 0, [("sq", (P, CHUNKS, 384), BF)])
-PLAN += pack("MA", 0, [("sz", (P, 3, MINE), BF), ("mg", (P, 3, MINE), BF), ("gT", (P, 3, 384), BF), ("sqj", (P, MINE), BF)])
+PLAN += pack("MA", 0, [("sz", (P, 3, MINE), BF), ("mg", (P, 3, MINE), BF), ("gT", (P, 3, 384), BF), ("gT24", (P, 3, 24), BF), ("sqj", (P, MINE), BF)])
 PLAN += pack("MA", 7680, [("Rb", (P, 384), F32), ("uS", (P, 5, 392), BF), ("valT", (P, 3, 384), BF), ("putT", (P, 384), BF), ("getT", (P, 384), BF)])
 PLAN += pack("MA", 16992, [
     ("dg", (P, 20, 128), BF), ("dskip", (P, 3, 128), BF), ("mvrow", (17, 128), BF), ("trow", (4, 640), BF), ("brow3", (1, 18), BF),
~~~

Data race: the race detector should stop the run with RaceCondition between a remote write of rv and the ACT Square that writes sqj, in the 160 bytes of MA from 7680 to 7840.

~~~text
tile_stack_unet_mamba780_pythia1b.py: 34 modules, 1662 lines
E   concourse.bass_interp.WorkerRaceCondition: Worker process crashed during simulation: 2 (exit code 1), 3 (exit code 1), 4 (exit code 1), 5 (exit code 1), 6 (exit code 1), 7 (exit code 1), 8 (exit code 1)
E   Worker 2 raised bass_rust.RaceCondition: Multi-core race on timed_kernel/rv_238: prior op issued by core 1, current op issued by core 0 (detected on core 1)
E   WRITE(timed_kernel/rv_238) without proper synchronization with prior op WRITE(timed_kernel/sqj_176) which is core 1 Activation instruction #125, but this WRITE is only synchronized with core 1 Activation instructions through #123.
E   Prior Instruction I-2331 : ACT Activation wait:S[mg_sq]>=2 out=[dt.bfloat16@timed_kernel/sqj_176_set:[[384, 128], [1, 384]], dt.float32@timed_kernel/ssq_202_set:[[3, 128], [1, 1]]] in=[dt.bfloat16@timed_kernel/mg_173_set:[[1152, 128], [1, 384]], 0, 1, 0] func=ActivationFunctionType.Square  update:S[mg_sq]++1 layer=timed_kernel
E   Current Instruction I-3284 :  PL RemoteDMABroadcastHostgenTriggerAnt wait:S[po_dv]>=3 out=[dt.float32@timed_kernel/rv_238_set:[[384, 128], [1, 384]]] in=[dt.float32@timed_kernel/po_240_set:[[384, 128], [1, 384]]] contiguous_bytes=192 remote_sem=214 remote_sem_name=po_r local_sem_update=SyncUpdate(sync_type='semaphore', id=188, ant_name='mg_l', update_mode='sem-add-imm', update_value=16, update_reg=None) src_stride_d=192 src_stride_i=262144 src_stride_j=0 dst_stride_s=192 dst_stride_i=262144 dst_stride_j=0 dim_i=128 dim_j=1 dst_shared=False cce=0 cce_dtype=0 replica_group_size=8 port_peer_only=False  layer=timed_kernel
E   Prior WRITE AP: PhysicalAccessPattern(ap=[[384, 128], [1, 384]], offset=0, dtype=dt.bfloat16, dynamic_ap_info=None, memref='timed_kernel/sqj_176', memsetref='timed_kernel/sqj_176_set', shape_register=None, bass_ap=None)
E   Current WRITE AP: PhysicalAccessPattern(ap=[[384, 128], [1, 48]], offset=0, dtype=dt.float32, dynamic_ap_info=None, memref='timed_kernel/rv_238', memsetref='timed_kernel/rv_238_set', shape_register=None, bass_ap=None)
E   Shadow view of prior WRITE:1699
E   Shadow view of current WRITE:2604
E   Prior Instruction Traceback:
E     File "test_sim_stack_unet_mamba780_pythia1b.py", line 1161, in test_tile_stack_unet_mamba780_pythia1b
E       _rtest()
E     File "test_sim_stack_unet_mamba780_pythia1b.py", line 867, in test_tile_stack_unet_mamba780_pythia1b
E       _ret = tile_stack_unet_mamba780_pythia1b_kernel(tc, ins, outs)
E     File "src/main.py:9, in tile_stack_unet_mamba780_pythia1b_kernel
E       schedule__run(common_kernel__Kernel(tc, ins, outs))
E     File "src/schedule.py:157, in schedule__run
E       schedule__mamba_layer(k, y0)
E     File "src/schedule.py:104, in schedule__mamba_layer
E       mamba_gate__gate(k, c, bank)
E     File "src/mamba/gate.py:20, in mamba_gate__gate
E       a.activation(s["sqj"][:], s["mg"][:, c], common_kernel__ACT.Square, accum_out=s["ssq"][:, c : c + 1]).then_inc(k.sem("mg.sq"), 1)
E   Current Instruction Traceback:
E     File "test_sim_stack_unet_mamba780_pythia1b.py", line 1161, in test_tile_stack_unet_mamba780_pythia1b
E       _rtest()
E     File "test_sim_stack_unet_mamba780_pythia1b.py", line 867, in test_tile_stack_unet_mamba780_pythia1b
E       _ret = tile_stack_unet_mamba780_pythia1b_kernel(tc, ins, outs)
E     File "src/main.py:9, in tile_stack_unet_mamba780_pythia1b_kernel
E       schedule__run(common_kernel__Kernel(tc, ins, outs))
E     File "src/schedule.py:160, in schedule__run
E       schedule__pythia_layer(k, y1)
E     File "src/schedule.py:137, in schedule__pythia_layer
E       pythia_output__send(k, b[6])
E     File "src/pythia/output.py:32, in pythia_output__send
E       p.remote_dma_broadcast_einops(s["rv"][:], s["po"][:].rearrange("p c t -> p (c t)"), remote_sem=k.sem("po.r"), local_sem=k.sem("mg.l"),
E     File "concourse/bass.py", line 830, in remote_dma_broadcast_einops
E   (The other workers' errors are in this exception's `raised`, and on stderr.)
1 failed
~~~

## Why

In the changed schedule send comes before m_output.project, so the rv write into a peer no longer follows project's wait for mg.r 32, whose increments gate.send issues after mg.sq 3. The send still follows mo.r 32, which hand_over raises after mo.dv24 4, but that chain leaves out the last ACT Square into sqj. In src/mamba/plan.py, gT24 in CONST makes sqj end at MA byte 7680, where rv begins. Returning gT24 alone raised RaceCondition: core 0's rv write against core 1's sqj write, Activation #125, synchronized only through #123. The runs do not isolate the bank moves, pgain or the new counts. In these versions, sqj and rv sharing bytes held with send behind the mg.r wait and failed with send ahead of it; separate bytes held with send ahead.

Read before the verdict: src/schedule.py:60-139, src/mamba/plan.py:1-61, src/common/arena.py:1-35, src/schedule.py:1-60, src/unet/plan.py:1-75, src/mamba/ssd.py:1-77, src/mamba/output.py:1-75, src/mamba/gate.py:1-48, src/pythia/attention.py:1-52, src/pythia/output.py:1-47.
